# Will this change to a Trainium2 kernel pass its check?

The kernel runs 3 model parts in a row (lintf, moonenc, read2) on the 8 cores of one Trainium2 chip. It is written with Tile and Bass and kept as a source tree under src/, which a build step joins into one file. The check builds it, runs it in the instruction-level simulator with the race detector on, and compares the outputs with a reference. The source before the change passes.

## The change

~~~diff
--- a/src/lintf/merge.py
+++ b/src/lintf/merge.py
@@ -14,9 +14,10 @@
         mm.chain(pe, banks.bank(K.pairs, n)[:96, :], [(K.c.ident1[:], L.xo[:, 512 * n : 512 * n + 512])], stop=False)
 def columns(K):
     pe, act, c = K.pe, K.act, K.c
+    pe.wait_ge(K.vec, 2)
     for n in ("l.b_mup", "m.g_a0", "m.g_m0", "m.g_a1", "m.g_m1"):
         pe.wait_ge(K.ring[N[n] % RING], 16 * (N[n] // RING + 1))
-    up, gains = banks.half(K.pairs, 2)[:, :8], banks.half(K.pairs, 3)[: MC.KP, :16]
+    up, gains = banks.half(K.pairs, 6)[:, :8], banks.half(K.pairs, 7)[: MC.KP, :16]
     vectors.turn(pe, c, up, C.VEC_UP, 1, 512, 4)
     vectors.turn(pe, c, gains, MC.VEC, 4, MC.D, MC.KB).then_inc(K.vec, 1)
     act.wait_ge(K.vec, 3)
--- a/src/lintf/mix.py
+++ b/src/lintf/mix.py
@@ -1,17 +1,18 @@
 from src.common import banks, exchange, mm
 from src.common.names import AF, OP, P
 from src.lintf.project import DONE, V
-PE = {"scores": (1, 5), "k": (3, 7), "states": (4, 9), "out": (8, 10), "turned": (11, 12)}
+PE = {"k": (1, 6), "scores": (2, 7), "states": (4, 9), "out": (5, 10), "turned": (11, 12)}
 AC = {"k": (1, 4), "states": (3, 6), "turned": (7, 8)}
 TURNED_K = (range(3), range(3, 5))
 SLOTS = (range(3), range(3, 5))
-SCORES, OUT, TURNED = ((4, 6), (4, 5)), (2, 6), (3, 7)
+KTURN, SCORES, OUT, TURNED = (2, 0), ((3, 0), (4, 5)), (2, 6), (3, 7)
 def turned_k(K, g):
     pe, act, L, M = K.pe, K.act, K.l, K.lm
     tiles = TURNED_K[g]
-    out = banks.half(K.pairs, 0)
-    pe.wait_ge(M.dv1, DONE[g]["k"])
-    pe.wait_ge(*((M.ac2, AC["k"][0]) if g else (M.ac1, 18)))
+    out = banks.half(K.pairs, KTURN[g])
+    pe.wait_ge(M.dv1, DONE[1]["k"] if g else 27)
+    if g:
+        pe.wait_ge(M.dv2, 2)
     mm.turn(pe, K.c.ident, [(out[:, n * P : (n + 1) * P], L.kT[:, c * P : (c + 1) * P]) for n, c in enumerate(tiles)]).then_inc(M.pe2, 1)
     act.wait_ge(M.pe2, PE["k"][g])
     dst = L.ktok[:, tiles[0] : tiles[-1] + 1, :].rearrange("p c e -> p (c e)")
@@ -19,7 +20,8 @@
 def scores(K, g):
     pe, L, M = K.pe, K.l, K.lm
     pe.wait_ge(M.dv1, DONE[g]["q"])
-    pe.wait_ge(*((M.dv2, 2) if g else (M.ac1, V[0])))
+    if g == 0:
+        pe.wait_ge(M.ac1, 16)
     for i in range(3):
         tok = slice((3 * g + i) * P, (3 * g + i + 1) * P)
         for h in range(2):
@@ -40,8 +42,7 @@
     act.wait_ge(K.made, 11)
     pe.wait_ge(M.ac2, AC["k"][g])
     pe.wait_ge(M.ac1, V[g])
-    if g:
-        pe.wait_ge(M.ac2, AC["states"][0])
+    pe.wait_ge(*((M.ac2, AC["states"][0]) if g else (M.ac1, 18)))
     acc = banks.bank(K.pairs, 1)
     for s in slots:
         out = acc[:, (s - slots[0]) * 130 : (s - slots[0] + 1) * 130]
@@ -56,8 +57,6 @@
     pe, L, M = K.pe, K.l, K.lm
     pe.wait_ge(M.dv2, 2 * g + 2)
     pe.wait_ge(M.ac1, V[g])
-    if g == 0:
-        pe.wait_ge(K.vec, 5)
     for i in range(3 * g, 3 * g + 3):
         tok = slice(i * P, (i + 1) * P)
         out = banks.bank(K.pairs, OUT[g])[:, (i % 3) * 130 : (i % 3 + 1) * 130]
--- a/src/lintf/program.py
+++ b/src/lintf/program.py
@@ -16,46 +16,46 @@
     norm1.rows(K)
     norm1.turns(K, 0)
     norm1.columns(K)
-    spin(7, 3)
     norm1.turns(K, 1)
-    spin(7, 1)
+    merge.columns(K)
     norm1.turns(K, 2)
-    spin(7, 2)
+    spin(4, 2)
     norm1.out(K, 0, K.act, range(8))
     project.sums(K, 0, "kqv")
     project.elu_act(K, 0)
     project.elu_dve(K, 0, "k")
     for i in range(3, 6):
         norm1.turns(K, i)
-    spin(7, 2)
+    spin(7, 3)
     norm1.out(K, 1, K.dve, range(4, 8))
     norm1.out(K, 1, K.act, range(4))
     project.v_out(K, 0)
     project.elu_dve(K, 0, "q")
-    project.sums(K, 1, "kq")
-    mix.scores(K, 0)
+    def between():
+        mix.turned_k(K, 0)
+        mix.scores(K, 0)
+    project.sums(K, 1, "kq", between)
     for h in range(2):
         mix.masked(K, 0, h)
-    mix.turned_k(K, 0)
+    mix.states(K, 0)
     project.elu_act(K, 1)
     project.sums(K, 1, "v")
-    mix.states(K, 0)
     project.v_out(K, 1)
-    project.elu_dve(K, 1, "k")
-    project.elu_dve(K, 1, "q")
-    merge.columns(K)
+    mix.outputs(K, 0)
+    for s in "kq":
+        project.elu_dve(K, 1, s)
+    mix.turned_k(K, 1)
     mix.scores(K, 1)
     for h in range(2):
         mix.masked(K, 1, h)
-    mix.turned_k(K, 1)
-    mix.outputs(K, 0)
     mix.states(K, 1)
     mix.divided(K, 0)
-    spin(3, 1)
+    spin(2, 1)
     mix.outputs(K, 1)
     mix.divided(K, 1)
     mix.turned(K, 0)
     merge.residual(K)
+    spin(5, 2)
     mix.turned(K, 1)
     mix.send(K)
 def run(K):
--- a/src/lintf/project.py
+++ b/src/lintf/project.py
@@ -21,7 +21,7 @@
             for n in ("b_" + s, "w" + s):
                 pe.wait_ge(K.ring[N["l." + n] % RING], 16 * (N["l." + n] // RING + 1))
     else:
-        pe.wait_ge(M.dv2 if "v" in names else M.dv1, 2 if "v" in names else DONE[0]["k"])
+        pe.wait_ge(M.ac1 if "v" in names else M.dv1, V[0] if "v" in names else DONE[0]["k"])
     for s in names:
         bias = K.c.rows[row, BIAS[s] : BIAS[s] + P]
         out = acc[s].rearrange("p (i t) -> p i t", i=3)
--- a/src/order.py
+++ b/src/order.py
@@ -1,7 +1,10 @@
+EARLY = ("l.g_a", "l.b_a", "l.g_m", "l.b_m", "l.b_mup", "m.g_a0", "m.g_m0", "m.g_a1", "m.g_m1")
+FIRST = (
+    "l.x0", "l.x1", "l.x2", "l.x3", "l.b_k", "l.b_q", "l.b_v", "l.wk", "l.wq", "l.x4", "l.wv", "l.x5",
+    "l.b_o", "l.wo0", "l.wo1", "l.wu0", "l.wu1", "l.wd", "l.b_mdown", "m.b_dn",
+)
 OWN = ("l.xo", "m.cos", "m.sin")
 REST = (
-    "l.x0", "l.x1", "l.x2", "l.g_a", "l.b_a", "l.g_m", "l.b_m", "l.b_k", "l.b_q", "l.b_v", "l.wk", "l.wq", "l.x3", "l.wv", "l.x4", "l.x5",
-    "l.b_mup", "m.g_a0", "m.g_m0", "m.g_a1", "m.g_m1", "l.b_o", "l.b_mdown", "m.b_dn", "l.wo0", "l.wo1", "l.wu0", "l.wu1", "l.wd",
     ("lm", "land_mix", 16), ("lm", "out_mix", 16), "m.up0", "m.b_up0",
     ("lm", "land_h3", 16), ("lm", "out_h", 64), "r.tab0", "m.wq0", "m.wk0", "m.wv0",
     ("lm", "land_p3", 16), ("lm", "out_p", 64), "m.wo0", "r.tab1",
@@ -10,6 +13,5 @@
     ("mm", "land_qkv1", 16), ("mm", "out_qkv1", 32), "m.dn1", "r.g_m", "r.g_out", "r.tab3",
     ("mm", "land_mix1", 16), ("mm", "out_mix1", 16), "r.tab4", "r.gate", "r.up", "r.tab5", "r.wd",
 )
-_NAMES = [x for x in REST if isinstance(x, str)]
-N = {name: n for n, name in enumerate(_NAMES[:16] + list(OWN) + _NAMES[16:])}
+N = {name: n for n, name in enumerate(EARLY + FIRST + OWN + tuple(x for x in REST if isinstance(x, str)))}
 
--- a/src/schedule.py
+++ b/src/schedule.py
@@ -28,11 +28,12 @@
     K.ins = {n: {k[len(n) + 1 :]: v for k, v in ins.items() if k.startswith(n + "_")} for n in ("lintf", "moonenc", "read2")}
     return K
 def weights(K):
-    pid = K.act.partition_id()
-    own = lintf_loads.own(K.l, K.ins["lintf"], pid) | moonenc_loads.own(K.c, K.ins["moonenc"], pid)
-    stream.run(K.act, K, order.OWN, order.N, own)
     loads = lintf_loads.loads(K.l, K.c, K.ins["lintf"]) | moonenc_loads.loads(K.m, K.c, K.ins["moonenc"]) | read2_loads.loads(K.r, K.ins["read2"])
-    stream.run(K.sp, K, order.REST, order.N, loads)
+    stream.run(K.act, K, order.EARLY, order.N, loads)
+    stream.run(K.sp, K, order.FIRST, order.N, loads)
+    pid = K.sp.partition_id()
+    loads |= lintf_loads.own(K.l, K.ins["lintf"], pid) | moonenc_loads.own(K.c, K.ins["moonenc"], pid)
+    stream.run(K.sp, K, order.OWN + order.REST, order.N, loads)
 def spread_results(K, y0, y1):
     K.pool.wait_ge(K.rm.land_h2, 16)
     exchange.gather(K.pool, y0[:, :, :], K.l.y[:], K.rm.land_y0, K.rm.sent, "R p f -> S R p f")
~~~

## Review

The change moves mix, merge and project calls in src/lintf/program.py and rewrites waits and banks. No result has been seen yet. What does src/lintf/mix.py hold before the change: which semaphores, counts and banks do turned_k, scores, states and outputs use?

~~~text
$ cat -n src/lintf/mix.py | sed -n '1,80p'
1	from src.common import banks, exchange, mm
2	from src.common.names import AF, OP, P
3	from src.lintf.project import DONE, V
4	PE = {"scores": (1, 5), "k": (3, 7), "states": (4, 9), "out": (8, 10), "turned": (11, 12)}
5	AC = {"k": (1, 4), "states": (3, 6), "turned": (7, 8)}
6	TURNED_K = (range(3), range(3, 5))
7	SLOTS = (range(3), range(3, 5))
8	SCORES, OUT, TURNED = ((4, 6), (4, 5)), (2, 6), (3, 7)
9	def turned_k(K, g):
10	    pe, act, L, M = K.pe, K.act, K.l, K.lm
11	    tiles = TURNED_K[g]
12	    out = banks.half(K.pairs, 0)
13	    pe.wait_ge(M.dv1, DONE[g]["k"])
14	    pe.wait_ge(*((M.ac2, AC["k"][0]) if g else (M.ac1, 18)))
15	    mm.turn(pe, K.c.ident, [(out[:, n * P : (n + 1) * P], L.kT[:, c * P : (c + 1) * P]) for n, c in enumerate(tiles)]).then_inc(M.pe2, 1)
16	    act.wait_ge(M.pe2, PE["k"][g])
17	    dst = L.ktok[:, tiles[0] : tiles[-1] + 1, :].rearrange("p c e -> p (c e)")
18	    act.activation(dst, out[:, : len(tiles) * P], AF.Copy).then_inc(M.ac2, 1)
19	def scores(K, g):
20	    pe, L, M = K.pe, K.l, K.lm
21	    pe.wait_ge(M.dv1, DONE[g]["q"])
22	    pe.wait_ge(*((M.dv2, 2) if g else (M.ac1, V[0])))
23	    for i in range(3):
24	        tok = slice((3 * g + i) * P, (3 * g + i + 1) * P)
25	        for h in range(2):
26	            rows = slice(64 * h, 64 * h + 64)
27	            out = banks.bank(K.pairs, SCORES[g][h])[:, i * P : (i + 1) * P]
28	            m = pe.matmul(out, L.kT[rows, tok], L.qT[rows, tok], start=True, stop=True, skip_group_check=True)
29	            if i == 2:
30	                m.then_inc(M.pe2, 1)
31	def masked(K, g, h):
32	    dve, L, M = K.dve, K.l, K.lm
33	    dve.wait_ge(M.pe2, PE["scores"][g] + h)
34	    src = banks.bank(K.pairs, SCORES[g][h])[:, : 3 * P].rearrange("p (i t) -> p i t", t=P)
35	    mask = K.c.mask[:].unsqueeze(1).to_broadcast([P, 3, P])
36	    dve.tensor_tensor(L.A[:, h, 3 * g : 3 * g + 3, :], src, mask, OP.mult).then_inc(M.dv2, 1)
37	def states(K, g):
38	    pe, act, L, M = K.pe, K.act, K.l, K.lm
39	    slots = SLOTS[g]
40	    act.wait_ge(K.made, 11)
41	    pe.wait_ge(M.ac2, AC["k"][g])
42	    pe.wait_ge(M.ac1, V[g])
43	    if g:
44	        pe.wait_ge(M.ac2, AC["states"][0])
45	    acc = banks.bank(K.pairs, 1)
46	    for s in slots:
47	        out = acc[:, (s - slots[0]) * 130 : (s - slots[0] + 1) * 130]
48	        last = mm.chain(pe, out, [(L.ktok[:, c, :], L.va[:, c].rearrange("p h e -> p (h e)")) for c in range(s + 1)])
49	    last.then_inc(M.pe2, 1)
50	    act.wait_ge(M.pe2, PE["states"][g])
51	    src = acc[:, : len(slots) * 130].rearrange("p (s e) -> p s e", e=130)
52	    for h in range(2):
53	        rows, cols = slice(64 * h, 64 * h + 64), slice(65 * h, 65 * h + 65)
54	        act.activation(L.state[rows, slots[0] : slots[-1] + 1, cols], src[rows, :, cols], AF.Copy).then_inc(M.ac2, 1)
55	def outputs(K, g):
56	    pe, L, M = K.pe, K.l, K.lm
57	    pe.wait_ge(M.dv2, 2 * g + 2)
58	    pe.wait_ge(M.ac1, V[g])
59	    if g == 0:
60	        pe.wait_ge(K.vec, 5)
61	    for i in range(3 * g, 3 * g + 3):
62	        tok = slice(i * P, (i + 1) * P)
63	        out = banks.bank(K.pairs, OUT[g])[:, (i % 3) * 130 : (i % 3 + 1) * 130]
64	        for h in range(2):
65	            last = mm.chain(pe, out[:, 65 * h : 65 * h + 65], [(L.A[:, h, i, :], L.va[:, i, h, :])], start=h == 0, stop=i == 0)
66	        if i in (1, 4):
67	            pe.wait_ge(M.ac2, AC["states"][g])
68	        if i:
69	            last = mm.chain(pe, out, [(L.qT[:, tok], L.state[:, i - 1, :])], start=False)
70	    last.then_inc(M.pe2, 1)
71	def divided(K, g):
72	    dve, L, M = K.dve, K.l, K.lm
73	    dve.wait_ge(M.pe2, PE["out"][g])
74	    tiles = slice(3 * g, 3 * g + 3)
75	    out = banks.bank(K.pairs, OUT[g])[:, :390].rearrange("p (i h e) -> p i h e", i=3, h=2)
76	    den = L.den[:, tiles, :]
77	    dve.tensor_scalar(den, out[:, :, :, 64], 1e-6, None, OP.add).then_inc(M.dv2, 1)
78	    dve.wait_ge(M.dv2, 3 * g + 5)
79	    dve.reciprocal(den, den).then_inc(M.dv2, 1)
80	    dve.wait_ge(M.dv2, 3 * g + 6)
~~~

mix.py lines 9 to 80 showed pe2, ac2, dv2, ac1 and dv1 counts and the banks of half 0, bank 1, SCORES and OUT; DONE and V come from project. What does src/lintf/project.py set for DONE, V, its banks and the increments of ac1 and dv1?

~~~text
$ cat -n src/lintf/project.py | sed -n '1,80p'
1	from src.common import banks
2	from src.common.names import AF, OP, P
3	from src.common.stream import RING
4	from src.lintf import config as C
5	from src.order import N
6	BANKS = ({"q": 4, "k": 5, "v": 6}, {"q": 7, "k": 5, "v": 6})
7	SUMS = ({"k": 4, "q": 5, "v": 6}, {"k": 10, "q": 11, "v": 12})
8	RELU = ({"k": 11, "q": 12}, {"k": 20, "q": 21})
9	DONE = ({"k": 25, "q": 30}, {"k": 31, "q": 32})
10	V = (19, 24)
11	BIAS = {"q": 0, "k": P, "v": 2 * P}
12	ORDER = (range(8), (4, 0, 5, 1, 6, 2, 7, 3))
13	def sums(K, g, names, meanwhile=None):
14	    pe, L, M = K.pe, K.l, K.lm
15	    row = slice(C.ROW_QK, C.ROW_QK + 1)
16	    ones = K.c.ones[row, :].unsqueeze(1).to_broadcast([1, 3, P])
17	    acc = {s: banks.bank(K.pairs, BANKS[g][s])[:, : C.HALF] for s in names}
18	    if g == 0:
19	        pe.wait_ge(K.vec, 2)
20	        for s in names:
21	            for n in ("b_" + s, "w" + s):
22	                pe.wait_ge(K.ring[N["l." + n] % RING], 16 * (N["l." + n] // RING + 1))
23	    else:
24	        pe.wait_ge(M.dv2 if "v" in names else M.dv1, 2 if "v" in names else DONE[0]["k"])
25	    for s in names:
26	        bias = K.c.rows[row, BIAS[s] : BIAS[s] + P]
27	        out = acc[s].rearrange("p (i t) -> p i t", i=3)
28	        left, right = (K.c.ones[row, :], bias.unsqueeze(1).to_broadcast([1, 3, P])) if s == "v" else (bias, ones)
29	        pe.matmul(out, left, right, start=True, stop=False, skip_group_check=True)
30	    for n, j in enumerate(ORDER[g]):
31	        if n == 4 and meanwhile:
32	            meanwhile()
33	        if g == 0:
34	            pe.wait_ge(M.ac1, 3 + j)
35	        elif "k" in names:
36	            pe.wait_ge(M.ac1 if j < 4 else M.dv1, 15 + j if j < 4 else 22 + j)
37	        stop = n == 7
38	        for s in names:
39	            w = {"q": L.wq, "k": L.wk, "v": L.wv}[s][:, j, :]
40	            if s != "v":
41	                last = pe.matmul(acc[s], w, L.hT[:, j, g * C.HALF : (g + 1) * C.HALF], start=False, stop=stop, skip_group_check=True)
42	            else:
43	                for i in range(3):
44	                    tokens = L.hT[:, j, g * C.HALF + i * P : g * C.HALF + (i + 1) * P]
45	                    last = pe.matmul(acc[s][:, i * P : (i + 1) * P], tokens, w, start=False, stop=stop, skip_group_check=True)
46	            if stop:
47	                last.then_inc(M.pe1, 1)
48	def elu_act(K, g):
49	    act, L, M = K.act, K.l, K.lm
50	    for s in "kq":
51	        act.wait_ge(M.pe1, SUMS[g][s])
52	        if g == 1:
53	            act.wait_ge(M.dv1, DONE[0][s])
54	        src = banks.bank(K.pairs, BANKS[g][s])[:, : C.HALF]
55	        act.activation(L.e[:, "qk".index(s), :], src, AF.Relu, scale=-1.0).then_inc(M.ac1, 1)
56	    for s in "kq":
57	        e = L.e[:, "qk".index(s), :]
58	        act.wait_ge(M.ac1, RELU[g][s])
59	        act.activation(e, e, AF.Exp, scale=-1.0).then_inc(M.ac1, 1)
60	def elu_dve(K, g, s):
61	    dve, L, M = K.dve, K.l, K.lm
62	    out = (L.qT if s == "q" else L.kT)[:, g * C.HALF : (g + 1) * C.HALF]
63	    src = banks.bank(K.pairs, BANKS[g][s])[:, : C.HALF]
64	    dve.wait_ge(M.ac1, RELU[g][s] + 2)
65	    dve.scalar_tensor_tensor(out, src, 1.0, L.e[:, "qk".index(s), :], OP.add, OP.max).then_inc(M.dv1, 1)
66	def v_out(K, g):
67	    act, L, M = K.act, K.l, K.lm
68	    act.wait_ge(M.pe1, SUMS[g]["v"])
69	    act.wait_ge(K.made, 11)
70	    src = banks.bank(K.pairs, BANKS[g]["v"])[:, : C.HALF].rearrange("p (i h e) -> p i h e", i=3, h=2)
71	    act.activation(L.va[:, 3 * g : 3 * g + 3, :, 0:64], src, AF.Copy).then_inc(M.ac1, 1)
~~~

What is the full call order in src/lintf/program.py, and what is spin, before and after the calls that the change moves?

~~~text
$ cat -n src/lintf/program.py | sed -n '1,80p'
1	from src.common import banks, exchange, warm
2	from src.common.names import AF
3	from src.lintf import merge, mix, mlp, norm1, project
4	from src.moonenc import program as moonenc
5	from src.moonenc.project import tables
6	from src.read2 import fill
7	from src.read2.config import WINDOWS
8	def start(K):
9	    K.c.make(K.pool, K.made)
10	    K.pool.memset(K.l.va[:], 1.0).then_inc(K.made, 1)
11	    K.pool.memset(K.l.state[:], 0.0).then_inc(K.made, 1)
12	    exchange.credit(K.pool, K.lm.ready, K.lm.out_ready)
13	    K.c.picker(K.nc, K.made)
14	    K.pe.wait_ge(K.made, 3)
15	def heads(K, spin):
16	    norm1.rows(K)
17	    norm1.turns(K, 0)
18	    norm1.columns(K)
19	    spin(7, 3)
20	    norm1.turns(K, 1)
21	    spin(7, 1)
22	    norm1.turns(K, 2)
23	    spin(7, 2)
24	    norm1.out(K, 0, K.act, range(8))
25	    project.sums(K, 0, "kqv")
26	    project.elu_act(K, 0)
27	    project.elu_dve(K, 0, "k")
28	    for i in range(3, 6):
29	        norm1.turns(K, i)
30	    spin(7, 2)
31	    norm1.out(K, 1, K.dve, range(4, 8))
32	    norm1.out(K, 1, K.act, range(4))
33	    project.v_out(K, 0)
34	    project.elu_dve(K, 0, "q")
35	    project.sums(K, 1, "kq")
36	    mix.scores(K, 0)
37	    for h in range(2):
38	        mix.masked(K, 0, h)
39	    mix.turned_k(K, 0)
40	    project.elu_act(K, 1)
41	    project.sums(K, 1, "v")
42	    mix.states(K, 0)
43	    project.v_out(K, 1)
44	    project.elu_dve(K, 1, "k")
45	    project.elu_dve(K, 1, "q")
46	    merge.columns(K)
47	    mix.scores(K, 1)
48	    for h in range(2):
49	        mix.masked(K, 1, h)
50	    mix.turned_k(K, 1)
51	    mix.outputs(K, 0)
52	    mix.states(K, 1)
53	    mix.divided(K, 0)
54	    spin(3, 1)
55	    mix.outputs(K, 1)
56	    mix.divided(K, 1)
57	    mix.turned(K, 0)
58	    merge.residual(K)
59	    mix.turned(K, 1)
60	    mix.send(K)
61	def run(K):
62	    def spin(bank, count):
63	        warm.spin(K.pe, K.c.ident, banks.bank(K.pairs, bank), count)
64	    start(K)
65	    spin(4, 15)
66	    heads(K, spin)
67	    spin(5, 12)
68	    merge.sums(K)
69	    spin(5, 10)
70	    merge.normed(K)
71	    merge.turned(K)
72	    merge.spread(K)
73	    tables(K)
74	    moonenc.prepare(K)
75	    K.act.preload_act_table(AF.Gelu_apprx_tanh)
76	    spin(4, 15)
77	    mlp.up(K, 0)
78	    mlp.up(K, 1)
79	    for i in (0, 1):
80	        mlp.down(K, i)
~~~

mix.py lines 9 to 80 did not show norm1, whose turns, columns and out stand before the moved calls. Which banks, engines and counts does src/lintf/norm1.py use?

~~~text
$ cat -n src/lintf/norm1.py | sed -n '1,80p'
1	from src.common import banks, mm, norm, vectors
2	from src.common.names import AF, OP
3	from src.common.stream import RING
4	from src.lintf import config as C
5	from src.order import N
6	def columns(K):
7	    pe, act, c = K.pe, K.act, K.c
8	    for n in ("g_a", "b_a", "g_m", "b_m"):
9	        pe.wait_ge(K.ring[N["l." + n] % RING], 16 * (N["l." + n] // RING + 1))
10	    psum = banks.half(K.pairs, 5)
11	    vectors.turn(pe, c, psum, C.VEC, 4, C.D, 8).then_inc(K.vec, 1)
12	    act.wait_ge(K.vec, 1)
13	    vectors.out(act, c.cols[:, :32], psum, 4, 8).then_inc(K.vec, 1)
14	def stats(K, i):
15	    dve, L, M, n = K.dve, K.l, K.lm, N[f"l.x{i}"]
16	    dve.wait_ge(K.ring[n % RING], 16 * (n // RING + 1))
17	    norm.moments(dve, L.st[:, i % 2], L.x[:, i, :], C.D).then_inc(M.dv1, 1)
18	def rows(K):
19	    dve, pool, act, L, M = K.dve, K.pool, K.act, K.l, K.lm
20	    stats(K, 0)
21	    for i in range(C.TILES):
22	        mv, mean, var, rstd = L.mv[:, i], L.mv[:, i, 0:1], L.mv[:, i, 1:2], L.rstd[:, i : i + 1]
23	        dve.wait_ge(M.dv1, max(4 * i, 1))
24	        dve.bn_aggr(mv, L.st[:, i % 2]).then_inc(M.dv1, 1)
25	        dve.wait_ge(M.dv1, 4 * i + 2)
26	        dve.tensor_scalar(var, var, C.EPS, None, OP.add).then_inc(M.dv1, 1)
27	        pool.wait_ge(M.dv1, 4 * i + 3)
28	        norm.inverse(pool, rstd, var, K.c.half[:]).then_inc(M.po1, 1)
29	        if i < 5:
30	            stats(K, i + 1)
31	        dve.wait_ge(M.po1, i + 1)
32	        if i < 2:
33	            norm.minus(dve, L.nmr[:, i : i + 1], mean, rstd).then_inc(M.dv1, 1)
34	            act.wait_ge(M.dv1, 4 * i + 5)
35	            norm.center_act(act, L.xh[:, i, :], L.x[:, i, :], L.nmr[:, i : i + 1], rstd).then_inc(M.ac1, 1)
36	        else:
37	            if i > 2:
38	                dve.wait_ge(M.pe1, i - 2)
39	            norm.center(dve, L.xh[:, i % 3, :], L.x[:, i, :], mean, rstd).then_inc(M.dv1, 1)
40	def turns(K, i):
41	    pe, L, M = K.pe, K.l, K.lm
42	    pe.wait_ge(M.ac1 if i < 2 else M.dv1, i + 1 if i < 2 else min(4 * i + 5, 24))
43	    x = L.xh[:, i % 3, :].rearrange("p (c j) -> p j c", j=8)
44	    for b in range(4):
45	        if i == 3:
46	            pe.wait_ge(M.ac1, 2 * b + 4)
47	        out = banks.half(K.pairs, b)[:, :768].rearrange("p (j i c) -> p j i c", j=2, i=3)
48	        last = mm.turn(pe, K.c.ident, [(out[:, j, i % 3, :], x[:, 2 * b + j, :]) for j in range(2)])
49	    last.then_inc(M.pe1, 1)
50	def out(K, g, engine, blocks):
51	    c, L, M = K.c.cols, K.l, K.lm
52	    engine.wait_ge(K.vec, 2)
53	    engine.wait_ge(M.pe1, 3 if g == 0 else 9)
54	    for j in blocks:
55	        src = banks.half(K.pairs, j // 2)[:, (j % 2) * C.HALF : (j % 2 + 1) * C.HALF]
56	        dst, gain, bias = L.hT[:, j, g * C.HALF : (g + 1) * C.HALF], c[:, C.G_A[j] : C.G_A[j] + 1], c[:, C.B_A[j] : C.B_A[j] + 1]
57	        if engine is K.act:
58	            engine.activation(dst, src, AF.Identity, scale=gain, bias=bias).then_inc(M.ac1, 1)
59	        else:
60	            engine.tensor_scalar(dst, src, gain, bias, OP.mult, OP.add).then_inc(M.dv1, 1)
~~~

mix.py lines 9 to 80 did not show merge, whose columns call moves to an earlier place. What do columns and residual in src/lintf/merge.py write, on which engines, and with which vec counts?

~~~text
$ cat -n src/lintf/merge.py | sed -n '1,60p'
1	from src.common import banks, exchange, mm, norm, vectors
2	from src.common.names import AF, OP
3	from src.common.stream import RING
4	from src.lintf import config as C
5	from src.lintf import mix
6	from src.moonenc import config as MC
7	from src.order import N
8	def residual(K):
9	    pe, L = K.pe, K.l
10	    pe.wait_ge(K.lm.ac2, mix.AC["states"][1])
11	    for n in ("xo", "b_o"):
12	        pe.wait_ge(K.ring[N["l." + n] % RING], 16 * (N["l." + n] // RING + 1))
13	    for n in range(2):
14	        mm.chain(pe, banks.bank(K.pairs, n)[:96, :], [(K.c.ident1[:], L.xo[:, 512 * n : 512 * n + 512])], stop=False)
15	def columns(K):
16	    pe, act, c = K.pe, K.act, K.c
17	    for n in ("l.b_mup", "m.g_a0", "m.g_m0", "m.g_a1", "m.g_m1"):
18	        pe.wait_ge(K.ring[N[n] % RING], 16 * (N[n] // RING + 1))
19	    up, gains = banks.half(K.pairs, 2)[:, :8], banks.half(K.pairs, 3)[: MC.KP, :16]
20	    vectors.turn(pe, c, up, C.VEC_UP, 1, 512, 4)
21	    vectors.turn(pe, c, gains, MC.VEC, 4, MC.D, MC.KB).then_inc(K.vec, 1)
22	    act.wait_ge(K.vec, 3)
23	    vectors.out(act, c.cols[:, C.B_UP : C.B_UP + 4], up, 1, 4).then_inc(K.vec, 1)
24	    vectors.out(act, c.cols[: MC.KP, MC.GAIN : MC.GAIN + 16], gains, 4, MC.KB).then_inc(K.vec, 1)
25	def sums(K):
26	    pe, L, M = K.pe, K.l, K.lm
27	    pe.wait_ge(M.land_mix, 16)
28	    for n in ("wo0", "wo1"):
29	        pe.wait_ge(K.ring[N["l." + n] % RING], 16 * (N["l." + n] // RING + 1))
30	    for n in range(2):
31	        at = slice(512 * n, 512 * n + 512)
32	        mm.chain(pe, banks.bank(K.pairs, n)[:96, :], [(L.mixA[:, r, :], L.wo[:, r, at]) for r in range(8)], start=False).then_inc(M.pe3, 1)
33	def normed(K):
34	    dve, act, pool, L, M = K.dve, K.act, K.pool, K.l, K.lm
35	    half = [banks.bank(K.pairs, n)[:96, :] for n in range(2)]
36	    st, mv, rstd, nmr = L.st[:96, 0], L.mv[:96, 0], L.rstd[:96, 0:1], L.nmr[:96, 0:1]
37	    for n in range(2):
38	        dve.wait_ge(M.pe3, 1 + n)
39	        last = norm.moments(dve, st[:, n : n + 1], half[n], 512)
40	    last.then_inc(M.dv3, 1)
41	    dve.wait_ge(M.dv3, 1)
42	    dve.bn_aggr(mv, st).then_inc(M.dv3, 1)
43	    dve.wait_ge(M.dv3, 2)
44	    dve.tensor_scalar(mv[:, 1:2], mv[:, 1:2], C.EPS, None, OP.add).then_inc(M.dv3, 1)
45	    pool.wait_ge(M.dv3, 3)
46	    norm.inverse(pool, rstd, mv[:, 1:2], K.c.half[:96]).then_inc(M.po3, 1)
47	    dve.wait_ge(M.po3, 1)
48	    norm.minus(dve, nmr, mv[:, 0:1], rstd).then_inc(M.dv3, 1)
49	    norm.center(dve, L.xh2[:, :512], half[0], mv[:, 0:1], rstd).then_inc(M.dv3, 1)
50	    act.wait_ge(M.dv3, 4)
51	    norm.center_act(act, L.xh2[:, 512:], half[1], nmr, rstd).then_inc(M.ac3, 1)
52	def turned(K):
53	    pe, act, dve, L, M, c = K.pe, K.act, K.dve, K.l, K.lm, K.c.cols
54	    pe.wait_ge(M.dv3, 5)
55	    pe.wait_ge(M.ac3, 1)
56	    x = L.xh2[:].rearrange("p (c j) -> p j c", j=8)
57	    for n, blocks in enumerate((range(5), range(5, 8))):
58	        out = banks.half(K.pairs, 2 + n)
59	        mm.turn(pe, K.c.ident, [(out[:, (j % 5) * 96 : (j % 5 + 1) * 96], x[:, j, :]) for j in blocks]).then_inc(M.pe3, 1)
60	    dve.wait_ge(M.pe3, 3)
~~~

merge.py lines 15 to 24 put columns in half 2 and half 3 of the banks before the change, and the change names half 6 and half 7. What do banks.bank and banks.half map to, and where are pairs made?

~~~text
$ grep -rnE 'def (bank|half)|return .*pairs|pairs =|pairs\[|psum|PSUM' src
src/common/mm.py:2:    pairs = list(pairs)
src/common/banks.py:3:    return [nc.alloc_psum_tensor(f"pair{k}", [P, 2, 512], F32) for k in range(4)]
src/common/banks.py:4:def bank(pairs, k):
src/common/banks.py:5:    return pairs[k // 2][:, k % 2, :]
src/common/banks.py:6:def half(pairs, k):
src/common/banks.py:7:    return pairs[k // 2][:, k % 2, :].bitcast(BF)
src/common/vectors.py:2:def turn(pe, c, psum, at, n, width, blocks):
src/common/vectors.py:6:        out = psum[: width // blocks, j * step : j * step + n]
src/common/vectors.py:9:def out(act, cols, psum, n, blocks):
src/common/vectors.py:11:    src = psum[:, : blocks * step].rearrange("p (j v) -> p j v", v=step)[:, :, :n]
src/moonenc/project.py:33:    qk = K.pairs[1][: C.OWN, :, : C.D].rearrange("p t (h e) -> p t h e", e=C.E)
src/moonenc/normed.py:34:        pairs = [(bank[: C.KP, b * C.OWN : (b + 1) * C.OWN], x[:, 2 * n + b, :]) for b in range(2)]
src/moonenc/attend.py:10:        pairs = [(out[:, n * P : (n + 1) * P], x[:, i, cols]) for n, i in enumerate(tiles)]
src/moonenc/attend.py:28:        out = K.pairs[i % 2][:, n, :384]
src/moonenc/attend.py:33:    softmax.minus_max(K.dve, K.m.nm[:, i : i + 1], K.pairs[i % 2][:, :, :384]).then_inc(K.mm.mx, 1)
src/moonenc/attend.py:40:    softmax.exps(act, pr, K.pairs[i % 2][:, :, :384], M.nm[:, i : i + 1], M.rs[:, i : i + 1]).then_inc(T.ex, 1)
src/moonenc/attend.py:51:def out_of_psum(K, l, i):
src/moonenc/attend.py:91:            out_of_psum(K, l, i - 1)
src/moonenc/attend.py:97:            out_of_psum(K, l, i)
src/read2/readout.py:20:    out = [K.pairs[g % 2][:, n, :] for n in range(2)]
src/read2/readout.py:34:    softmax.minus_max(dve, raw, K.pairs[g % 2][:]).then_inc(T.mx, 1)
src/read2/readout.py:49:    softmax.exps(act, pr, K.pairs[g % 2][:], R.nm[:, g : g + 1], R.gs[:, g : g + 1], R.rmsA[:]).then_inc(T.ex, 1)
src/read2/readout.py:77:    out = K.pairs[0 if final else 3][:, :, : C.HALF]
src/read2/readout.py:82:        pairs = [(R.pT[:, g % 2, v, :], R.tab[:, g * C.TILES + v, n * C.HALF : (n + 1) * C.HALF]) for v in range(C.TILES)]
src/read2/mlp.py:86:    R, z = K.r, K.pairs[0][: C.OWN, :, : C.HALF]
src/read2/mlp.py:93:    z = K.pairs[0][: C.OWN, :, : C.HALF]
src/read2/fill.py:25:            pairs = [(out[:, t * P : (t + 1) * P], R.tab[:, g * C.TILES + t, b * P : (b + 1) * P]) for t in range(C.TILES)]
src/read2/fill.py:27:            pairs = [(out[64 * (t // 4) : 64 * (t // 4) + 64, (t % 4) * P : (t % 4 + 1) * P], R.tab[:, g * C.TILES + t, 512:]) for t in range(C.TILES)]
src/lintf/norm1.py:10:    psum = banks.half(K.pairs, 5)
src/lintf/norm1.py:11:    vectors.turn(pe, c, psum, C.VEC, 4, C.D, 8).then_inc(K.vec, 1)
src/lintf/norm1.py:13:    vectors.out(act, c.cols[:, :32], psum, 4, 8).then_inc(K.vec, 1)
src/lintf/mlp.py:66:    pairs = [(K.c.pick[:, 80 - 16 * i : 176 - 16 * i], L.got[:, i, : C.NEXT]) for i in range(i0, i0 + n)]
src/lintf/late.py:36:        pairs = [(c.ones[row, :96], c.rows[row, at])] + [(c.pick[:, 80 - 16 * i : 176 - 16 * i], L.got[:, i, at]) for i in range(6)]
~~~

The files read so far showed ring semaphores waited at 16 times a quotient plus one, with the index from order.N. How does src/common/stream.py issue the loads, and does it wait for an earlier load of the same ring slot?

~~~text
$ cat -n src/common/stream.py | sed -n '1,60p'
1	RING = 16
2	def ring(tc):
3	    return [tc.alloc_semaphore(f"load{k}") for k in range(RING)]
4	def run(queue, K, names, numbers, loads):
5	    for name in names:
6	        if not isinstance(name, str):
7	            marks, semaphore, count = name
8	            queue.wait_ge(getattr(getattr(K, marks), semaphore), count)
9	            continue
10	        n = numbers[name]
11	        if n >= RING:
12	            queue.wait_ge(K.ring[n % RING], 16 * (n // RING))
13	        queue.dma_start(*loads[name]).then_inc(K.ring[n % RING], 16)
~~~

banks.py lines 3 to 7 showed bank k and half k are one PSUM bank, half being its bf16 view; stream.py line 12 showed a load n of 16 or more waits for the slot's earlier load. Hazards: bank 6 columns against sums v, bank 7 against spin, spin(2, 1) against divided, cols without vec 5, slot order. Which lines wait on or increment K.vec in src/lintf?

~~~text
$ grep -rnE 'K\.vec|B_UP|VEC|GAIN' src/lintf
src/lintf/norm1.py:11:    vectors.turn(pe, c, psum, C.VEC, 4, C.D, 8).then_inc(K.vec, 1)
src/lintf/norm1.py:12:    act.wait_ge(K.vec, 1)
src/lintf/norm1.py:13:    vectors.out(act, c.cols[:, :32], psum, 4, 8).then_inc(K.vec, 1)
src/lintf/norm1.py:52:    engine.wait_ge(K.vec, 2)
src/lintf/mix.py:60:        pe.wait_ge(K.vec, 5)
src/lintf/config.py:10:B_UP = 48
src/lintf/config.py:11:VEC, VEC_UP = 0, 64
src/lintf/mlp.py:24:        act.wait_ge(K.vec, 5)
src/lintf/mlp.py:29:            act.activation(L.hid[:, m, i * P : (i + n) * P], src, AF.Gelu_apprx_tanh, bias=c[:, C.B_UP + m : C.B_UP + m + 1]).then_inc(M.hid, 1)
src/lintf/project.py:19:        pe.wait_ge(K.vec, 2)
src/lintf/merge.py:20:    vectors.turn(pe, c, up, C.VEC_UP, 1, 512, 4)
src/lintf/merge.py:21:    vectors.turn(pe, c, gains, MC.VEC, 4, MC.D, MC.KB).then_inc(K.vec, 1)
src/lintf/merge.py:22:    act.wait_ge(K.vec, 3)
src/lintf/merge.py:23:    vectors.out(act, c.cols[:, C.B_UP : C.B_UP + 4], up, 1, 4).then_inc(K.vec, 1)
src/lintf/merge.py:24:    vectors.out(act, c.cols[: MC.KP, MC.GAIN : MC.GAIN + 16], gains, 4, MC.KB).then_inc(K.vec, 1)
src/lintf/loads.py:19:        out["l." + name] = _row(c.vec, C.VEC + n, ins[name])
src/lintf/loads.py:27:        "l.b_mup": _row(c.vec, C.VEC_UP, ins["b_mup"]),
~~~

program.py lines 62 to 63 showed spin calling warm.spin with K.pe, ident, a whole bank and a count. Which columns of the bank does src/common/warm.py write, and does it wait on anything?

~~~text
$ cat -n src/common/warm.py | sed -n '1,30p'
1	from src.common.names import P
2	def spin(pe, ident, bank, count):
3	    out = bank.rearrange("p (n c) -> p n c", c=P)
4	    rhs = ident[:].unsqueeze(1).to_broadcast([P, 4, P])
5	    for _ in range(count):
6	        pe.matmul(out, ident[:], rhs, start=True, stop=True)
~~~

warm.py holds no waits, and its line 6 writes all 512 columns. mix.py lines 71 to 80 showed divided(0) reading bank 2 on dve after pe2. What do the rest of divided, turned and send wait on, read and write?

~~~text
$ cat -n src/lintf/mix.py | sed -n '80,125p'
80	    dve.wait_ge(M.dv2, 3 * g + 6)
81	    mix = L.mix[:, tiles, :].rearrange("p i (h e) -> p i h e", h=2)
82	    dve.tensor_tensor(mix, out[:, :, :, 0:64], den.unsqueeze(3).to_broadcast([P, 3, 2, 64]), OP.mult).then_inc(M.dv2, 1)
83	def turned(K, g):
84	    pe, act, L, M = K.pe, K.act, K.l, K.lm
85	    pe.wait_ge(M.dv2, 3 * g + 7)
86	    out = banks.half(K.pairs, TURNED[g])
87	    mm.turn(pe, K.c.ident, [(out[:, n * P : (n + 1) * P], L.mix[:, 3 * g + n, :]) for n in range(3)]).then_inc(M.pe2, 1)
88	    act.wait_ge(M.pe2, PE["turned"][g])
89	    dst = L.mixT[:, :, 3 * g : 3 * g + 3, :].rearrange("p s i r -> p i s r")
90	    act.activation(dst, out[:, : 3 * P].rearrange("p (i s r) -> p i s r", i=3, r=16), AF.Copy).then_inc(M.ac2, 1)
91	def send(K):
92	    pool, L, M = K.pool, K.l, K.lm
93	    pool.wait_ge(M.ready, 16)
94	    pool.wait_ge(M.ac2, AC["turned"][1])
95	    exchange.scatter(pool, L.mixA[:], L.mixT[:].rearrange("p s i r -> p s (i r)"), M.land_mix, M.out_mix, "R p S f -> S p R f")
~~~

Bank 6 is written by bias rows with only vec 2 and ring waits. Which waits does pe hold in src/lintf, so that none between outputs(0) and spin(2, 1), nor between columns and sums(0), stays unread?

~~~text
$ grep -rnE 'pe\.wait_ge\(' src/lintf
src/lintf/norm1.py:9:        pe.wait_ge(K.ring[N["l." + n] % RING], 16 * (N["l." + n] // RING + 1))
src/lintf/norm1.py:42:    pe.wait_ge(M.ac1 if i < 2 else M.dv1, i + 1 if i < 2 else min(4 * i + 5, 24))
src/lintf/norm1.py:46:            pe.wait_ge(M.ac1, 2 * b + 4)
src/lintf/mix.py:13:    pe.wait_ge(M.dv1, DONE[g]["k"])
src/lintf/mix.py:14:    pe.wait_ge(*((M.ac2, AC["k"][0]) if g else (M.ac1, 18)))
src/lintf/mix.py:21:    pe.wait_ge(M.dv1, DONE[g]["q"])
src/lintf/mix.py:22:    pe.wait_ge(*((M.dv2, 2) if g else (M.ac1, V[0])))
src/lintf/mix.py:41:    pe.wait_ge(M.ac2, AC["k"][g])
src/lintf/mix.py:42:    pe.wait_ge(M.ac1, V[g])
src/lintf/mix.py:44:        pe.wait_ge(M.ac2, AC["states"][0])
src/lintf/mix.py:57:    pe.wait_ge(M.dv2, 2 * g + 2)
src/lintf/mix.py:58:    pe.wait_ge(M.ac1, V[g])
src/lintf/mix.py:60:        pe.wait_ge(K.vec, 5)
src/lintf/mix.py:67:            pe.wait_ge(M.ac2, AC["states"][g])
src/lintf/mix.py:85:    pe.wait_ge(M.dv2, 3 * g + 7)
src/lintf/mlp.py:12:            pe.wait_ge(K.ring[load % RING], 16 * (load // RING + 1))
src/lintf/mlp.py:13:    pe.wait_ge(getattr(M, f"land_h{p}"), 16)
src/lintf/mlp.py:17:            pe.wait_ge(M.hid, 2 * (g - 3) + 2)
src/lintf/mlp.py:33:        pe.wait_ge(K.ring[N["l.wd"] % RING], 16 * (N["l.wd"] // RING + 1))
src/lintf/mlp.py:34:    pe.wait_ge(M.hid, 4 * sum(first <= i for first, _ in C.PIECES))
src/lintf/mlp.py:36:        pe.wait_ge(M.ac3, 4 + i)
src/lintf/mlp.py:38:        pe.wait_ge(M.pd if i % 2 else M.pa, (i - 3) // 2 + 1)
src/lintf/mlp.py:56:    pe.wait_ge(K.ring[N["l.b_mdown"] % RING], 16 * (N["l.b_mdown"] // RING + 1))
src/lintf/mlp.py:57:    pe.wait_ge(M.dv3, 10)
src/lintf/mlp.py:58:    pe.wait_ge(M.ac3, 4)
src/lintf/mlp.py:64:    pe.wait_ge(getattr(M, f"land_p{p}"), 16)
src/lintf/project.py:19:        pe.wait_ge(K.vec, 2)
src/lintf/project.py:22:                pe.wait_ge(K.ring[N["l." + n] % RING], 16 * (N["l." + n] // RING + 1))
src/lintf/project.py:24:        pe.wait_ge(M.dv2 if "v" in names else M.dv1, 2 if "v" in names else DONE[0]["k"])
src/lintf/project.py:34:            pe.wait_ge(M.ac1, 3 + j)
src/lintf/project.py:36:            pe.wait_ge(M.ac1 if j < 4 else M.dv1, 15 + j if j < 4 else 22 + j)
src/lintf/merge.py:10:    pe.wait_ge(K.lm.ac2, mix.AC["states"][1])
src/lintf/merge.py:12:        pe.wait_ge(K.ring[N["l." + n] % RING], 16 * (N["l." + n] // RING + 1))
src/lintf/merge.py:18:        pe.wait_ge(K.ring[N[n] % RING], 16 * (N[n] // RING + 1))
src/lintf/merge.py:27:    pe.wait_ge(M.land_mix, 16)
src/lintf/merge.py:29:        pe.wait_ge(K.ring[N["l." + n] % RING], 16 * (N["l." + n] // RING + 1))
src/lintf/merge.py:54:    pe.wait_ge(M.dv3, 5)
src/lintf/merge.py:55:    pe.wait_ge(M.ac3, 1)
src/lintf/late.py:12:            pe.wait_ge(M.bd if by == "dve" else M.ba, gaps.count(C.LATE, w + 1, by))
src/lintf/late.py:31:    pe.wait_ge(M.land_b0, 16)
(42 lines in all)
~~~

The pe waits printed for src/lintf show none on vec 4 or 5, nor on dv2 above 4, at the two places that matter. Both bank hazards stay unguarded. Does the check report a data race?

## Verdict

1. The change puts the columns PSUM into banks 6 and 7 before turns(2), turns the spin after divided(0) from bank 3 to bank 2, drops the vec 5 wait, and reorders loads and counts.
2. Loads: stream.py line 12 orders slots; act loads have numbers below 16, so no slot cycle. vec stays ordered: pe now waits for vec 2 before adding 3; mlp.py line 24 still awaits 5.
3. Counts: pe2 runs 1, 2-3, 4, 5, 6, 7-8, 9, 10, as in PE; no cycle found. Bank 2 for KTURN is freed by dv1 27, bank 0 by ac1 16, bank 1 by ac1 18, bank 6 by ac1 19.
4. Bank 7: spin(7, 3) follows pe's waits on later act results (ac1 3 and up), so likely safe.
5. Bank 6: act reads up (merge.py line 23, vec 4). sums(0) then starts v's bias there with only vec 2 and ring waits (project.py lines 19-29); turns(2) waits for dv1 13, which dve reaches without act's columns. Before, up lay in bank 2, guarded by vec 5. Now nothing orders it: likely fires.
6. Bank 2: divided(0) on dve reads it until dv2 7. spin(2, 1) has no wait and writes all 512 columns; of dv1, dv2, ac2 and ac1, pe has awaited no more than 32, 2, 4 and 24. The old spin used bank 3. This likely fires too.
7. Heaviest: these unordered PSUM accesses, a data race.

Forecast: data race.

## The check

~~~text
tile_stack_lintf_moonenc_read2.py: 41 modules, 1766 lines
E   concourse.bass_interp.WorkerRaceCondition: Worker process crashed during simulation: 1 (exit code 1), 2 (exit code 1), 3 (exit code 1), 4 (exit code 1), 5 (exit code 1), 6 (exit code 1), 7 (exit code 1), 8 (exit code 1)
E   Worker 1 raised bass_rust.PsumBankConflict: PSUM bank conflict (core 0): PE WRITE(pair3) and the earlier PE WRITE(pair3) both use PSUM bank 6, partitions 0-31, and nothing orders them: the earlier instruction is PE instruction #43 and engine PE is only synchronized with PE instructions through #31. PSUM collision: two Tensor Engine matmuls from different row tiles (stationary operands at SBUF partitions 64 and 96, tiling mode 32x128) write the same PSUM bank quadrant (partitions 0-127 and 0-127) without ordering. The PE array runs different row tiles of one tiling mode concurrently; on trn2 this is NRT error 1004 (PSUM_COLLISION) at 4 or more fp32 columns per matmul and silently wrong sums at 1-2 columns. Order the two with a semaphore wait, or put them on different banks. (neuron-cc's scheduler fences such pairs, in a pass concourse does not run; Tile serializes the accesses to each PSUM bank.)
E   Prior Instruction I-478 :  PE Matmult out=[dt.bfloat16@pair3_set+6:[[2048, 128], [1, 1]]] in=[dt.bfloat16@timed_kernel/c_ident_94_set+8256:[[128, 1], [1, 1]], dt.bfloat16@timed_kernel/c_vec_100_set+65539:[[1024, 1], [4, 128]]] start_tensor_calc=True stop_tensor_calc=True is_transpose=True tile_size=(32, 128) tile_position=(64, 0)  layer=timed_kernel
E   Current Instruction I-516 :  PE Matmult out=[dt.float32@pair3_set:[[1024, 128], [1, 384]]] in=[dt.bfloat16@timed_kernel/c_rows_102_set+98560:[[1024, 1], [0, 3], [1, 128]], dt.bfloat16@timed_kernel/c_ones_98_set+12288:[[128, 1], [1, 128]]] start_tensor_calc=True stop_tensor_calc=False tile_size=(32, 128) tile_position=(96, 0)  layer=timed_kernel
E   Prior WRITE AP: PhysicalAccessPattern(ap=[[2048, 128], [1, 1]], offset=7, dtype=dt.bfloat16, dynamic_ap_info=None, memref='pair3', memsetref='pair3_set', shape_register=None, bass_ap=None)
E   Current WRITE AP: PhysicalAccessPattern(ap=[[1024, 128], [1, 384]], offset=0, dtype=dt.float32, dynamic_ap_info=None, memref='pair3', memsetref='pair3_set', shape_register=None, bass_ap=None)
E   Prior Instruction Traceback:
E     File "test_sim_stack_lintf_moonenc_read2.py", line 1161, in test_tile_stack_lintf_moonenc_read2
E       _rtest()
E     File "test_sim_stack_lintf_moonenc_read2.py", line 867, in test_tile_stack_lintf_moonenc_read2
E       _ret = tile_stack_lintf_moonenc_read2_kernel(tc, ins, outs)
E     File "src/main.py:12, in tile_stack_lintf_moonenc_read2_kernel
E       schedule__run(tc, ins, outs)
E     File "src/schedule.py:63, in schedule__run
E       lintf_program__run(K)
E     File "src/lintf/program.py:66, in lintf_program__run
E       lintf_program__heads(K, spin)
E     File "src/lintf/program.py:20, in lintf_program__heads
E       lintf_merge__columns(K)
E     File "src/lintf/merge.py:21, in lintf_merge__columns
E       common_vectors__turn(pe, c, up, lintf_config__VEC_UP, 1, 512, 4)
E     File "src/common/vectors.py:7, in common_vectors__turn
E       last = pe.transpose(out, src[:, j, :], c.ident[at : at + n, at : at + n])
E   Current Instruction Traceback:
E     File "test_sim_stack_lintf_moonenc_read2.py", line 1161, in test_tile_stack_lintf_moonenc_read2
E       _rtest()
E     File "test_sim_stack_lintf_moonenc_read2.py", line 867, in test_tile_stack_lintf_moonenc_read2
E       _ret = tile_stack_lintf_moonenc_read2_kernel(tc, ins, outs)
E     File "src/main.py:12, in tile_stack_lintf_moonenc_read2_kernel
E       schedule__run(tc, ins, outs)
E     File "src/schedule.py:63, in schedule__run
E       lintf_program__run(K)
E     File "src/lintf/program.py:66, in lintf_program__run
E       lintf_program__heads(K, spin)
E     File "src/lintf/program.py:24, in lintf_program__heads
E       lintf_project__sums(K, 0, "kqv")
E     File "src/lintf/project.py:29, in lintf_project__sums
E       pe.matmul(out, left, right, start=True, stop=False, skip_group_check=True)
E   (The other workers' errors are in this exception's `raised`, and on stderr.)
1 failed
~~~

## Finding the cause

The check named bank 6: the transpose of merge.py line 21 and the bias matmul of project.py line 29, both on PE, with the dve read of bank 2 still open. Which spin and vec lines does the changed src/lintf hold?

~~~text
$ grep -rnE 'spin\(|K\.vec, [0-9]\)|divided\(K, 0|^(KTURN|SCORES)' src/lintf
src/lintf/norm1.py:11:    vectors.turn(pe, c, psum, C.VEC, 4, C.D, 8).then_inc(K.vec, 1)
src/lintf/norm1.py:12:    act.wait_ge(K.vec, 1)
src/lintf/norm1.py:13:    vectors.out(act, c.cols[:, :32], psum, 4, 8).then_inc(K.vec, 1)
src/lintf/norm1.py:52:    engine.wait_ge(K.vec, 2)
src/lintf/mix.py:8:KTURN, SCORES, OUT, TURNED = (2, 0), ((3, 0), (4, 5)), (2, 6), (3, 7)
src/lintf/mlp.py:24:        act.wait_ge(K.vec, 5)
src/lintf/project.py:19:        pe.wait_ge(K.vec, 2)
src/lintf/merge.py:17:    pe.wait_ge(K.vec, 2)
src/lintf/merge.py:22:    vectors.turn(pe, c, gains, MC.VEC, 4, MC.D, MC.KB).then_inc(K.vec, 1)
src/lintf/merge.py:23:    act.wait_ge(K.vec, 3)
src/lintf/merge.py:24:    vectors.out(act, c.cols[:, C.B_UP : C.B_UP + 4], up, 1, 4).then_inc(K.vec, 1)
src/lintf/merge.py:25:    vectors.out(act, c.cols[: MC.KP, MC.GAIN : MC.GAIN + 16], gains, 4, MC.KB).then_inc(K.vec, 1)
src/lintf/program.py:22:    spin(4, 2)
src/lintf/program.py:29:    spin(7, 3)
src/lintf/program.py:52:    mix.divided(K, 0)
src/lintf/program.py:53:    spin(2, 1)
src/lintf/program.py:58:    spin(5, 2)
src/lintf/program.py:62:    def spin(bank, count):
src/lintf/program.py:63:        warm.spin(K.pe, K.c.ident, banks.bank(K.pairs, bank), count)
src/lintf/program.py:65:    spin(4, 15)
src/lintf/program.py:67:    spin(5, 12)
src/lintf/program.py:69:    spin(5, 10)
src/lintf/program.py:76:    spin(4, 15)
src/lintf/program.py:94:    spin(4, 3)
~~~

The grep showed sums(0) awaiting vec 2 at project.py line 19, though act's last read in columns adds vec 5 at merge.py line 25, and spin(2, 1) at program.py line 53 with divided(0) before it. Do a wait for vec 5 and a spin on bank 3 order both reuses?

The message names bank 6: the transpose of up by merge.columns (merge.py line 21, stationary rows at partition 64), then the v bias matmul of sums(0) (project.py line 29, rows at partition 96). Nothing orders these two PE row tiles, since sums(0), before its bias matmuls, awaits besides loads only vec 2, which norm1.columns already reached (its ac1 waits at project.py line 34 come later); act's read of up (vec 4) is unordered as well. The change set it off by moving columns ahead of sums(0) and naming half 6. Vec 5 follows act's reads, which follow vec 3 from PE's last transpose, so awaiting 5 orders both. A second fault of the same change remains behind it: spin(2, 1) overwrites bank 2 while divided(0) on dve may read it. Bank 3 was last read by masked(0, 0), dv2 1, and turned_k(1) awaits dv2 2.

~~~diff
--- a/src/lintf/program.py
+++ b/src/lintf/program.py
@@ -50,7 +50,7 @@
         mix.masked(K, 1, h)
     mix.states(K, 1)
     mix.divided(K, 0)
-    spin(2, 1)
+    spin(3, 1)
     mix.outputs(K, 1)
     mix.divided(K, 1)
     mix.turned(K, 0)
--- a/src/lintf/project.py
+++ b/src/lintf/project.py
@@ -16,7 +16,7 @@
     ones = K.c.ones[row, :].unsqueeze(1).to_broadcast([1, 3, P])
     acc = {s: banks.bank(K.pairs, BANKS[g][s])[:, : C.HALF] for s in names}
     if g == 0:
-        pe.wait_ge(K.vec, 2)
+        pe.wait_ge(K.vec, 5)
         for s in names:
             for n in ("b_" + s, "w" + s):
                 pe.wait_ge(K.ring[N["l." + n] % RING], 16 * (N["l." + n] // RING + 1))
~~~

The kernel likely passes: bank 6 is then written after act has read up and after PE's transposes, bank 2 stays untouched until divided(0) has read it, and the wait for vec 5 closes no cycle, because act needs only vec 3 from PE before it.

~~~text
tile_stack_lintf_moonenc_read2.py: 41 modules, 1766 lines
Relative error of output 0 in the simulator: 3.095e-03
Relative error of output 1 in the simulator: 3.554e-03
Relative error of output 2 in the simulator: 9.596e-03
1 passed
~~~

The fix was run again with one part left out at a time (lines of the changed kernel):
- src/lintf/program.py:53: needed; without it: E   concourse.bass_interp.WorkerRaceCondition: Worker process crashed during simulation: 1 (exit code 1), 2 (exit code 1), 3 (exit code 1), 4 (exit code 1), 5 (exit code 1), 6 (exit code 1), 7 (exit c
- src/lintf/project.py:19: needed; without it: E   concourse.bass_interp.WorkerRaceCondition: Worker process crashed during simulation: 1 (exit code 1), 2 (exit code 1), 3 (exit code 1), 4 (exit code 1), 5 (exit code 1), 6 (exit code 1), 7 (exit c

## Why

The change moves merge.columns ahead of sums(0) and puts up in bank 6, where sums(0) starts the v bias. Before that bias, project.py line 19 still awaits vec 2, which merge.columns itself awaits. The first run raised PsumBankConflict between two PE writes to bank 6, merge.py line 21 and project.py line 29, from row tiles at partitions 64 and 96. Act's read of up is unawaited too, but the runs do not isolate it. Separately, spin(2, 1) writes bank 2 without awaiting divided(0)'s dve read. With vec 5 and spin(3, 1) the check passed; with either left out, WorkerRaceCondition returned, its printed line naming no access.

Before the change and in the version that passed, PE awaited vec 5 between merge.columns and its next write to up's bank; in the first run it did not.

Read before the verdict: src/lintf/mix.py:1-80, src/lintf/project.py:1-80, src/lintf/program.py:1-80, src/lintf/norm1.py:1-80, src/lintf/merge.py:1-60, src/common/stream.py:1-60, src/common/warm.py:1-30, src/lintf/mix.py:80-125.
